# Will this change to a Trainium2 kernel pass its check?

The kernel runs 3 model parts in a row (qformer, siglip, santa) on the 8 cores of one Trainium2 chip. It is written with Tile and Bass and kept as a source tree under src/, which a build step joins into one file. The check builds it, runs it in the instruction-level simulator with the race detector on, and compares the outputs with a reference. The source before the change passes.

## The change

~~~diff
--- a/src/common/arena.py
+++ b/src/common/arena.py
@@ -2,7 +2,7 @@
 BF16, F32 = mybir.dt.bfloat16, mybir.dt.float32
 ZONES = {
     "const": 5120,
-    "vec": 23552,
+    "vec": 26624,
     "act": 21760,
     "a0": 22528,
     "a1": 22528,
--- a/src/common/matmul.py
+++ b/src/common/matmul.py
@@ -15,6 +15,13 @@
         rows = slice(base, base + in_.shape[0])
         ins = s.kit.pe.transpose(out, in_, s.kit.consts.eye[rows, rows])
     return s.mark("pe", ins)
+def columns(s, bank, pieces, out):
+    kit = s.kit
+    for col, first, row in pieces:
+        spot = kit.f32(bank)[first : first + row.shape[1], col : col + 1]
+        ins = kit.pe.matmul(spot, row, kit.consts.ones[:, 0:1], start=True, stop=True)
+    made = s.mark("pe", ins)
+    return copy(s, "dve", out[:, :], kit.f32(bank)[:, : out.shape[1]], [made])
 def add_col(s, engine, out, in_, col, after=(), scale=None):
     if engine == "act":
         return s.op("act", after, s.kit.act.activation, out, in_, ACT.Identity, bias=col)
--- a/src/common/order.py
+++ b/src/common/order.py
@@ -1,7 +1,7 @@
 from contextlib import contextmanager
 ENGINES = ("pe", "act", "dve", "pool")
-RING = 4
-VECTORS = 5
+RING = 8
+VECTORS = 4
 class Lines:
     def __init__(self, tc):
         names = [*ENGINES, *(f"load{k}" for k in range(RING)), *(f"vec{k}" for k in range(VECTORS))]
--- a/src/qformer/close.py
+++ b/src/qformer/close.py
@@ -53,7 +53,7 @@
         flipped = flips(s, [(spots[t], plan.xn[:, 3 * i + t :: K]) for t in range(3)], ready)
         for t in range(3):
             k = slice(3 * i + t, 3 * i + t + 1)
-            gain, bias = columns[:, 0, k], columns[:, 1, k]
+            gain, bias = columns[:, k], columns[:, slice(K + k.start, K + k.stop)]
             marks.append(affine_col(s, engine, out[:, 3 * i + t, :], spots[t], gain, bias, [flipped]))
     return marks
 
--- a/src/qformer/cross.py
+++ b/src/qformer/cross.py
@@ -8,8 +8,8 @@
     s.wait("pe", *normed)
     for at, cols in ((out[:, 0:128], A), (out[LOW, 128:256], B)):
         done = chain(s, at, [(plan.w_cq[:, t, cols], plan.x1T[:, t, :]) for t in range(c.TILES)])
-    a = add_col(s, "dve", plan.cq_a[:, :], out[:, 0:128], plan.b_cq[:, 0:1], [done], scale=c.SCALE)
-    return a, add_col(s, "dve", plan.cq_b[:, :], out[LOW, 128:256], plan.b_cq[LOW, 1:2], scale=c.SCALE)
+    a = add_col(s, "dve", plan.cq_a[:, :], out[:, 0:128], plan.cols_cross[:, 0:1], [done], scale=c.SCALE)
+    return a, add_col(s, "dve", plan.cq_b[:, :], out[LOW, 128:256], plan.cols_cross[LOW, 1:2], scale=c.SCALE)
 def head(plan, h):
     if h < 2:
         at = slice(h * 64, (h + 1) * 64)
--- a/src/qformer/layer.py
+++ b/src/qformer/layer.py
@@ -1,14 +1,18 @@
 from src.common.exchange import gather, scatter
 from src.common.matmul import preload, warm
 from src.common.order import section
-from src.qformer import close, cross, fold, mlp, selfattn, source
+from src.qformer import close, cross, fold, mlp, scalars, selfattn, source
 from src.siglip import config as after
 ROWS = "R p n -> S p R n"
 FIRST = (6, 1)
 def self_attention(kit, plan, wires):
     consts = kit.consts
     with section(kit, "self_attention") as s:
-        warm(s, 9, 7)
+        warm(s, 7, 7)
+        biased = scalars.self_attention(s, plan, 6)
+        for engine in ("act", "dve"):
+            s.wait(engine, biased)
+        warm(s, 2, 7)
         turned = selfattn.turn(s, plan)
         scores, v_0, v_1 = selfattn.project(s, plan, turned)
         evacs = [source.turn(s, plan, 0, 2, "act")]
@@ -33,20 +37,24 @@
         s.banks([mixed[1]], 1)
         s.keep([marks[2]], plan.xs, plan.x, plan.xqT, plan.xsT, plan.w_q, plan.w_k, plan.w_v)
         s.keep([marks[2]], plan.q_a, plan.q_b, plan.k_a, plan.k_b)
-        s.keep([marks[2]], plan.v, plan.p, plan.pT, plan.b_q, plan.b_k, plan.b_v)
-        s.rest(plan.mem, plan.memT, *plan.soft.tensors, consts.eye, consts.zeros)
+        s.keep([marks[2]], plan.v, plan.p, plan.pT)
+        s.rest(plan.mem, plan.memT, plan.cols_self, *plan.soft.tensors, consts.eye, consts.zeros, consts.ones)
     wires.post("mix1", [gather(plan.all1[:, :, :], plan.mix1[:, :], ROWS)])
 def source_keys(kit, plan, wires, stream):
     with section(kit, "source_keys") as s:
         started = close.residual(s, FIRST, plan.b_o, plan.x)
-        a = source.keys(s, plan, 2)
-        s.op("pool", (), kit.pool.tensor_copy, plan.norm_a[:, :, :], plan.norm_a16[:, :, :])
+        biased = scalars.source(s, plan, 3)
+        a = source.keys(s, plan, 2, [biased])
         gate = s.gate(a)
+        normed = scalars.first_norm(s, plan, 7)
         s.keep([a], plan.ck_a)
         s.banks([a], 2)
-        s.keep([started], plan.x, plan.b_o, kit.consts.eye, kit.consts.ones)
+        s.banks([biased], 3)
+        s.banks([normed], 7)
+        s.keep([started], plan.x, plan.b_o, kit.consts.eye)
+        s.keep([normed], kit.consts.ones)
         s.banks([started], *FIRST)
-        s.rest(plan.memT, plan.w_ck, plan.b_ck, plan.norm_a, plan.norm_a16)
+        s.rest(plan.memT, plan.w_ck, plan.cols_source)
     stream.batch("vec1", gate)
     wires.swap("keys a", source.swap(plan, "keys a"))
 def first_close(kit, plan, wires, stream):
@@ -59,8 +67,11 @@
         projected = close.project(s, plan, FIRST, plan.mixT, plan.w_o)
         gate = s.gate(projected[1])
         evac = []
-        fill = lambda: evac.append(source.third_head(s, plan, 4, paired))
-        normed = close.norm(s, plan, FIRST, (0, 3), projected, plan.x1T, plan.norm_a, fill)
+        def fill():
+            evac.append(source.third_head(s, plan, 4, paired))
+            evac.append(scalars.cross(s, plan, 7))
+        normed = close.norm(s, plan, FIRST, (0, 3), projected, plan.x1T, plan.cols_a, fill)
+        s.banks(evac[1:], 7)
         out = evac[0]()
         s.keep(out[:1], plan.ck_b)
         s.keep(out[1:], plan.v_2)
@@ -69,8 +80,8 @@
         s.banks([normed[2]], 0)
         s.banks([normed[5]], 3)
         s.banks([normed[2], normed[5]], *FIRST)
-        s.rest(plan.mixT, plan.xn, plan.w_o, plan.w_ck, plan.w_cv, plan.w_2, plan.memT, plan.b_ck)
-        s.rest(plan.norm_a, *plan.stats.tensors, kit.consts.eye, kit.consts.power)
+        s.rest(plan.mixT, plan.xn, plan.w_o, plan.w_ck, plan.w_cv, plan.w_2, plan.memT, plan.cols_source)
+        s.rest(plan.cols_a, *plan.stats.tensors, kit.consts.eye, kit.consts.power, kit.consts.ones)
     stream.batch("vec2", gate)
     wires.swap("keys b", source.swap(plan, "keys b"))
 SCORES = (4, 5, 6, 7, 0, 1)
@@ -94,12 +105,11 @@
         s.keep([asked[1]], plan.cq_a, plan.cq_b)
         s.keep(exps, plan.cp, plan.soft.sm)
         s.keep([exps[1], tops[1]], plan.soft.nb)
-        s.rest(plan.x1T, plan.w_cq, plan.b_cq, plan.ck_a, plan.v_2, plan.w_cv, plan.memT, kit.consts.eye)
+        s.rest(plan.x1T, plan.w_cq, plan.cols_cross, plan.ck_a, plan.v_2, plan.w_cv, plan.memT, kit.consts.eye)
     wires.swap("values", source.swap(plan, "values"))
     return exps
 def cross_attention(kit, plan, wires, stream):
     with section(kit, "cross_attention") as s:
-        s.op("pool", (), kit.pool.tensor_copy, plan.norm_c[:, :, :], plan.norm_c16[:, :, :])
         scored = cross.scores(s, plan, SCORES, (2,), ())
         gate = s.gate(scored[1])
         exps = [cross.exponentials(s, plan, 1, SCORES, ())]
@@ -113,7 +123,7 @@
         third = cross.turn(s, plan, 2, 4, cross.spread(s, plan, 2, exps[1]))
         turned.append(third("dve"))
         marks.append(cross.mix(s, plan, CROSS_MIX, 2, turned[2]))
-        mixed = selfattn.finish_mix(s, CROSS_MIX, marks, plan.b_cv, plan.mix2)
+        mixed = selfattn.finish_mix(s, CROSS_MIX, marks, plan.cols_cross[:, 2:4], plan.mix2)
         preload(s, kit.ACT.Gelu_apprx_tanh)
         s.keep(mixed, plan.mix2)
         s.banks([mixed[0]], 5)
@@ -124,7 +134,7 @@
         s.banks([turned[2]], 4)
         s.keep([scored[1]], plan.cq_b, plan.ck_b)
         s.keep([marks[2]], plan.cv, plan.cpT)
-        s.rest(plan.cp, plan.b_cv, plan.norm_c, plan.norm_c16)
+        s.rest(plan.cp, plan.cols_cross)
         s.rest(*plan.soft.tensors, kit.consts.eye, kit.consts.zeros, kit.consts.spill)
     stream.batch("w_up", gate)
     wires.post("mix2", [gather(plan.all2[:, :, :], plan.mix2[:, :], ROWS)])
@@ -134,6 +144,7 @@
         close.residual_turned(s, rows, plan.b_co, plan.x1T)
         pack.turn(s, 2)
         mlp.start(s, plan, sums)
+        s.wait("pe", scalars.second_norm(s, plan, 3))
         warmed = warm(s, 7, 3)
         picked = close.pick(s, plan, plan.all2)
         gate = s.gate(picked[0])
@@ -145,7 +156,7 @@
         projected = close.project(s, plan, rows, plan.mixT, plan.w_co)
         gate = s.gate(projected[1])
         s.keep(projected, plan.w_co)
-        normed = close.norm(s, plan, rows, (2, 3), projected, plan.x2T, plan.norm_c, lambda: warm(s, 10, 5))
+        normed = close.norm(s, plan, rows, (2, 3), projected, plan.x2T, plan.cols_c, lambda: warm(s, 10, 5))
         hid = [mlp.up(s, plan, pack, 0, banks[0], normed), mlp.up(s, plan, pack, 1, banks[1])]
         mlp.residual(s, plan, sums)
         for m in range(2, 6):
@@ -160,7 +171,7 @@
         s.banks([out[1]], 7)
         s.banks([hid[5]], 5, 6, 0, 1, 3)
         s.rest(plan.x2T, plan.mixT, plan.xn, plan.w_up, plan.w_down, plan.hid)
-        s.rest(pack.cols, plan.norm_c, *plan.stats.tensors, consts.eye, consts.power, consts.eye4, consts.zeros, consts.spill)
+        s.rest(pack.cols, plan.cols_c, *plan.stats.tensors, consts.eye, consts.power, consts.eye4, consts.zeros, consts.spill)
         s.banks([hid[5]], 2)
     stream.batch("w_o a of siglip", gate)
     wires.post("parts", [scatter(plan.parts[:, :], plan.part[:, :], "R (S r) n -> S (R r) n")])
--- a/src/qformer/loads.py
+++ b/src/qformer/loads.py
@@ -1,38 +1,28 @@
-from src.common.stream import by_blocks, by_rows, column, row
+from src.common.stream import by_blocks, by_rows, row
 from src.qformer import config as c
 def early_vectors(kit, plan):
     ins = kit.ins
-    heads = lambda name, low=(0, 64): head_columns(getattr(plan, name), ins["qformer_" + name], low)
-    b_o = row(plan.b_o, ins["qformer_b_o"])
-    return [*heads("b_k", (0,)), *heads("b_q", (0,))], heads("b_v"), [*heads("b_ck"), b_o, *columns(ins, plan.norm_a16, "a")]
+    rows = lambda *names: [row(getattr(plan, name), ins["qformer_" + name]) for name in names]
+    return rows("b_k", "b_q", "b_v"), rows("b_o", "b_ck", "g_a", "b_a")
 def source(kit, plan):
     ins = kit.ins
     load = lambda order, name: order(name, getattr(plan, name), ins["qformer_" + name])
-    mem = ins["qformer_mem"]
     yield "x", plan.xs, [(plan.xs[:, :, :], ins["qformer_x"].rearrange("(i p) n -> p i n", p=128))]
     yield from (load(by_blocks, name) for name in ("w_k", "w_q", "w_v"))
-    yield "mem", plan.mem, [(plan.mem[:, i, :], mem[i * 128 : (i + 1) * 128, :]) for i in range(4)]
+    yield load(by_blocks, "mem")
     yield load(by_blocks, "w_ck")
     yield "w_o", plan.w_o, mix_rows(plan.w_o, ins["qformer_w_o"])
     yield load(by_blocks, "w_cv")
     yield load(by_blocks, "w_cq")
-    cols = [part for name in ("b_cq", "b_cv") for part in head_columns(getattr(plan, name), ins["qformer_" + name])]
-    yield "vec1", None, cols
+    yield "vec1", None, [row(getattr(plan, name), ins["qformer_" + name]) for name in ("b_cq", "b_cv")]
     yield "w_co", plan.w_co, mix_rows(plan.w_co, ins["qformer_w_co"])
     yield load(by_blocks, "w_up")
     yield load(by_rows, "w_down")
 def late_vectors(kit, plan, pack):
     ins = kit.ins
     yield from pack.load_flat("b_up", ins["qformer_b_up"])
-    for name in ("b_co", "b_down", "g_m", "b_m"):
+    for name in ("b_co", "b_down", "g_m", "b_m", "g_c", "b_c"):
         yield row(getattr(plan, name), ins["qformer_" + name])
-    yield from columns(ins, plan.norm_c16, "c")
-def head_columns(tensor, src, low=(0, 64)):
-    third = [(tensor, tensor[h : h + 64, 1:2], src[128:192].unsqueeze(1)) for h in low]
-    return [(tensor, tensor[:, 0:1], src[0:128].unsqueeze(1)), *third]
-def columns(ins, tensor, name):
-    for i, kind in enumerate("gb"):
-        yield column(tensor, tensor[:, i, :], ins[f"qformer_{kind}_{name}"])
 def mix_rows(dst, src):
     grouped = src.rearrange("(g j) n -> j g n", j=c.COLS)
     pairs = src.rearrange("(j h r) n -> h r j n", h=2, r=c.COLS)
--- a/src/qformer/plan.py
+++ b/src/qformer/plan.py
@@ -91,15 +91,14 @@
         }
     def vectors(self, kit):
         row = lambda n: ([1, n], BF16)
-        items = dict.fromkeys(("b_q", "b_k", "b_v", "b_cq", "b_ck", "b_cv"), ([128, 2], BF16))
-        items |= {name: row(c.DIM) for name in ("b_o", "b_co", "b_down")}
-        items |= dict.fromkeys(("norm_a16", "norm_c16"), ([128, 2, c.TILES], BF16))
-        items |= dict.fromkeys(("norm_a", "norm_c"), ([128, 2, c.TILES], F32))
+        items = {name: row(c.COLS) for name in ("b_q", "b_k", "b_v", "b_cq", "b_ck", "b_cv")}
+        items |= {name: row(c.DIM) for name in ("b_o", "b_co", "b_down", "g_a", "b_a", "g_c", "b_c")}
+        items |= {f"cols_{name}": ([128, n], F32) for name, n in (("self", 6), ("source", 2), ("a", 12), ("cross", 4), ("c", 12))}
         items |= dict.fromkeys(("g_m", "b_m"), ([32, c.DIM], BF16))
         at = 0
         for name, tensor in kit.line_up("vec", items, at).items():
             setattr(self, name, tensor)
-        at = 6 * 32 + 3 * 2 * c.DIM + 2 * 32 + 2 * 64 + 2 * 2 * c.DIM
+        at = 6 * 384 + 7 * 2 * c.DIM + 3 * 32 + 2 * 64 + 2 * 2 * c.DIM
         self.soft = Soft(kit, "qs", "vec", at, 128, 12)
         self.stats = Stats(kit, "qn", "vec", at + Soft.size(12), 128, 3)
         self.end = at + Soft.size(12) + Stats.size(3)
--- /dev/null
+++ b/src/qformer/scalars.py
@@ -0,0 +1,31 @@
+from src.common.matmul import columns
+from src.qformer import config as c
+def heads(*rows):
+    pieces = []
+    for i, row in enumerate(rows):
+        third = row[:, 128:192]
+        pieces += [(2 * i, 0, row[:, 0:128]), (2 * i + 1, 0, third), (2 * i + 1, 64, third)]
+    return pieces
+def norm(gain, bias):
+    return [(i * c.TILES + k, 0, row[:, k :: c.TILES]) for i, row in enumerate((gain, bias)) for k in range(c.TILES)]
+def self_attention(s, plan, bank):
+    done = columns(s, bank, heads(plan.b_q, plan.b_k, plan.b_v), plan.cols_self)
+    s.keep([done], plan.b_q, plan.b_k, plan.b_v)
+    return done
+def source(s, plan, bank):
+    done = columns(s, bank, heads(plan.b_ck), plan.cols_source)
+    s.keep([done], plan.b_ck)
+    return done
+def first_norm(s, plan, bank):
+    done = columns(s, bank, norm(plan.g_a, plan.b_a), plan.cols_a)
+    s.keep([done], plan.g_a, plan.b_a, plan.cols_a)
+    return done
+def cross(s, plan, bank):
+    done = columns(s, bank, heads(plan.b_cq, plan.b_cv), plan.cols_cross)
+    s.keep([done], plan.b_cq, plan.b_cv, plan.cols_cross)
+    return done
+def second_norm(s, plan, bank):
+    done = columns(s, bank, norm(plan.g_c, plan.b_c), plan.cols_c)
+    s.keep([done], plan.g_c, plan.b_c, plan.cols_c)
+    return done
+
--- a/src/qformer/selfattn.py
+++ b/src/qformer/selfattn.py
@@ -28,10 +28,10 @@
     xq, _ = pick(s, plan, turned)
     columns(q[:, 0:128], plan.w_q, A, plan.xqT, after=[xq])
     q_done = columns(q[LOW, 128:256], plan.w_q, B, plan.xqT)
-    k_a_out = add_col(s, "act", plan.k_a[:, :], k_a, plan.b_k[:, 0:1], [k_a_done])
-    k_b_out = add_col(s, "act", plan.k_b[:, :], k_b, plan.b_k[LOW, 1:2], [k_b_done])
-    add_col(s, "dve", plan.q_a[:, :], q[:, 0:128], plan.b_q[:, 0:1], [q_done], scale=c.SCALE)
-    q_out = add_col(s, "dve", plan.q_b[:, :], q[LOW, 128:256], plan.b_q[LOW, 1:2], scale=c.SCALE)
+    k_a_out = add_col(s, "act", plan.k_a[:, :], k_a, plan.cols_self[:, 2:3], [k_a_done])
+    k_b_out = add_col(s, "act", plan.k_b[:, :], k_b, plan.cols_self[LOW, 3:4], [k_b_done])
+    add_col(s, "dve", plan.q_a[:, :], q[:, 0:128], plan.cols_self[:, 0:1], [q_done], scale=c.SCALE)
+    q_out = add_col(s, "dve", plan.q_b[:, :], q[LOW, 128:256], plan.cols_self[LOW, 1:2], scale=c.SCALE)
     v = []
     for i in range(2):
         out = kit.f32(i)[:, 0:192]
@@ -68,7 +68,7 @@
             turned[h - 1] = copy(s, *turned[h - 1])
     turned[2] = copy(s, *turned[2])
     marks = [mix_head(s, MIX, plan.v, plan.pT, 2, h, [turned[h], *v_marks]) for h in range(3)]
-    return marks, turned, finish_mix(s, MIX, marks, plan.b_v, plan.mix1)
+    return marks, turned, finish_mix(s, MIX, marks, plan.cols_self[:, 4:6], plan.mix1)
 MIX = (6, 1)
 def mix_head(s, banks, v, p_turned, tiles, h, after):
     low, high = slice(0, 64), slice(64, 128)
--- a/src/qformer/source.py
+++ b/src/qformer/source.py
@@ -11,10 +11,10 @@
     moves = [(spots[:, k, i * 128 : (i + 1) * 128], plan.mem[:, m + i, 8 + k :: K]) for i in range(2) for k in range(3)]
     flipped = flips(s, moves, after)
     return lambda: copy(s, engine, plan.memT[:, 8:11, m * 128 : (m + 2) * 128], spots, [flipped])
-def keys(s, plan, bank):
+def keys(s, plan, bank, biased):
     out = s.kit.f32(bank)
     done = chain(s, out, [(plan.w_ck[:, t, 0:128], plan.memT[:, t, :]) for t in range(K)])
-    return add_col(s, "dve", plan.ck_a[:, 0, :], out, plan.b_ck[:, 0:1], [done])
+    return add_col(s, "dve", plan.ck_a[:, 0, :], out, plan.cols_source[:, 0:1], [done, *biased])
 def pair_weights(s, plan):
     pool = s.kit.pool
     s.op("pool", (), pool.tensor_copy, plan.w_2[:, :, 0:64], plan.w_ck[:, :, 128:192])
@@ -22,7 +22,7 @@
 def third_head(s, plan, bank, paired):
     out = s.kit.f32(bank)
     done = chain(s, out, [(plan.w_2[:, t, :], plan.memT[:, t, :]) for t in range(K)], [paired])
-    k_out = lambda: add_col(s, "act", plan.ck_b[:, 0, :], out[LOW, :], plan.b_ck[LOW, 1:2], [done])
+    k_out = lambda: add_col(s, "act", plan.ck_b[:, 0, :], out[LOW, :], plan.cols_source[LOW, 1:2], [done])
     return lambda: (k_out(), copy(s, "dve", plan.v_2[HIGH, :], out[HIGH, :], [done]))
 def turn_back(s, plan, bank):
     spots = s.kit.bf16(bank)[:, 0:256].rearrange("p (m n) -> p m n", m=4)
--- a/src/schedule.py
+++ b/src/schedule.py
@@ -65,7 +65,7 @@
         zeros = kit.consts.fill(s)
         kit.read_half("dve")
         read = s.op("dve", (), kit.dve.memset, three.own32[:, ds(kit.half["dve"], 1)], 0.0)
-        for line, loads in zip(("vec0", "vec3", "vec4"), early_vectors(kit, one)):
+        for line, loads in zip(("vec0", "vec3"), early_vectors(kit, one)):
             small(s, line, "act", loads)
         built = kit.consts.build(s)
         s.keep([preload(s, kit.ACT.Exp, [zeros])], kit.consts.spill)
~~~

## Review

The diff changes RING from 4 to 8 and VECTORS from 5 to 4 in src/common/order.py, and scalars.py relies on mark, keep and wait of a section. This look reads order.py from the top: what do keep, wait, banks and rest do, and how are the load and vec lines named and counted?

~~~text
$ cat -n src/common/order.py | sed -n '1,80p'
1	from contextlib import contextmanager
2	ENGINES = ("pe", "act", "dve", "pool")
3	RING = 4
4	VECTORS = 5
5	class Lines:
6	    def __init__(self, tc):
7	        names = [*ENGINES, *(f"load{k}" for k in range(RING)), *(f"vec{k}" for k in range(VECTORS))]
8	        self.semaphores = {name: tc.alloc_semaphore(name) for name in names}
9	        self.gate, self.opened = tc.alloc_semaphore("gate"), 0
10	def whole(tensor):
11	    return tensor[tuple(slice(None) for _ in tensor.shape)]
12	class Section:
13	    def __init__(self, kit, lines, done):
14	        self.kit, self.lines, self.done = kit, lines, done
15	        self.count, self.reached = {}, {}
16	        self.engines = {"pe": kit.pe, "act": kit.act, "dve": kit.dve, "pool": kit.pool, "sp": kit.sp}
17	    def mark(self, line, ins, by=1):
18	        ins.then_inc(self.lines[line], by)
19	        self.count[line] = self.count.get(line, 0) + by
20	        return line, self.count[line]
21	    def wait(self, engine, *marks):
22	        for mark in marks:
23	            line, n = mark
24	            if self.reached.get((engine, line), 0) < n:
25	                self.engines[engine].wait_ge(self.lines[line], n)
26	                self.reached[engine, line] = n
27	    def op(self, engine, after, call, *args, **kwargs):
28	        self.wait(engine, *after)
29	        return self.mark(engine, call(*args, **kwargs))
30	    def gate(self, *marks):
31	        self.wait("pool", *marks)
32	        lines = self.kit.lines
33	        self.kit.pool.nop().then_inc(lines.gate, 1)
34	        lines.opened += 1
35	        return lines.opened
36	    def keep(self, marks, *tensors):
37	        for line, n in marks:
38	            self.done.setdefault((self.lines[line], n), []).extend(whole(t) for t in tensors)
39	    def rest(self, *tensors):
40	        self.keep([*self.count.items()], *tensors)
41	    def banks(self, marks, *numbers):
42	        self.keep(marks, *(self.kit.arena.banks[k] for k in numbers))
43	@contextmanager
44	def section(kit, name):
45	    done = {}
46	    with kit.tc.tile_critical(name=name, done=done):
47	        s = Section(kit, kit.lines.semaphores, done)
48	        yield s
49	        s.rest()
~~~

Lines 17-42 showed it: mark returns a line and a count, wait emits wait_ge on the section's count, keep files tensors under a reached mark, rest takes the last count of each line, banks keeps arena banks; names come from RING and VECTORS at line 7. The new columns function of the diff sits in matmul.py: which waits do transpose, copy, add_col and chain there emit?

~~~text
$ cat -n src/common/matmul.py | sed -n '1,75p'
1	from concourse import mybir
2	ALU = mybir.AluOpType
3	ACT = mybir.ActivationFunctionType
4	def chain(s, out, pairs, after=(), start=True, stop=True, each=None):
5	    s.wait("pe", *after)
6	    last = len(pairs) - 1
7	    for i, (lhs_t, rhs) in enumerate(pairs):
8	        if each:
9	            s.wait("pe", each[i])
10	        ins = s.kit.pe.matmul(out, lhs_t, rhs, start=start and i == 0, stop=stop and i == last)
11	    return s.mark("pe", ins)
12	def flips(s, moves, after=(), base=0):
13	    s.wait("pe", *after)
14	    for out, in_ in moves:
15	        rows = slice(base, base + in_.shape[0])
16	        ins = s.kit.pe.transpose(out, in_, s.kit.consts.eye[rows, rows])
17	    return s.mark("pe", ins)
18	def add_col(s, engine, out, in_, col, after=(), scale=None):
19	    if engine == "act":
20	        return s.op("act", after, s.kit.act.activation, out, in_, ACT.Identity, bias=col)
21	    call = s.engines[engine].tensor_scalar
22	    if scale is None:
23	        return s.op(engine, after, call, out, in_, col, None, ALU.add)
24	    return s.op(engine, after, call, out, in_, col, scale, ALU.add, ALU.mult)
25	def preload(s, func, after=()):
26	    spill = s.kit.consts.spill[:, :]
27	    return s.op("act", after, s.kit.act.activation, spill, s.kit.consts.zeros[:, 0:1], func)
28	def warm(s, n, bank):
29	    kit = s.kit
30	    for _ in range(n):
31	        ins = kit.pe.matmul(kit.f32(bank), kit.consts.zeros[:, :128], kit.consts.zeros[:, :], start=True, stop=True)
32	    return s.mark("pe", ins)
33	def affine_col(s, engine, out, in_, gain, bias, after=()):
34	    if engine == "act":
35	        return s.op("act", after, s.kit.act.activation, out, in_, ACT.Identity, bias=bias, scale=gain)
36	    return s.op(engine, after, s.engines[engine].tensor_scalar, out, in_, gain, bias, ALU.mult, ALU.add)
37	def copy(s, engine, out, in_, after=(), scale=None):
38	    if scale is not None and engine != "act":
39	        return s.op(engine, after, s.engines[engine].tensor_scalar, out, in_, scale, None, ALU.mult)
40	    if engine == "act":
41	        return s.op("act", after, s.kit.act.activation, out, in_, ACT.Copy, scale=1.0 if scale is None else scale)
42	    return s.op(engine, after, s.engines[engine].tensor_copy, out, in_)
~~~

The layer.py hunks of the diff insert columns into sections on banks 6, 3, 7, 7 and 3. Which instructions stand before and after the insertion in self_attention, and which banks are named there?

~~~text
$ cat -n src/qformer/layer.py | sed -n '1,80p'
1	from src.common.exchange import gather, scatter
2	from src.common.matmul import preload, warm
3	from src.common.order import section
4	from src.qformer import close, cross, fold, mlp, selfattn, source
5	from src.siglip import config as after
6	ROWS = "R p n -> S p R n"
7	FIRST = (6, 1)
8	def self_attention(kit, plan, wires):
9	    consts = kit.consts
10	    with section(kit, "self_attention") as s:
11	        warm(s, 9, 7)
12	        turned = selfattn.turn(s, plan)
13	        scores, v_0, v_1 = selfattn.project(s, plan, turned)
14	        evacs = [source.turn(s, plan, 0, 2, "act")]
15	        exps, v_1 = selfattn.soften(s, plan, scores, v_1)
16	        def fill(h):
17	            if h == 0:
18	                evacs.append(source.turn_rest(s, plan, 0, 3, "dve"))
19	            if h == 2:
20	                evacs.append(source.turn(s, plan, 1, 7, "dve"))
21	        marks, _, mixed = selfattn.mix(s, plan, exps, (v_0, v_1), fill)
22	        out = [evac() for evac in evacs]
23	        later = [
24	            source.turn(s, plan, 2, 4, "act"),
25	            source.turn(s, plan, 3, 0, "dve"),
26	            source.turn_rest(s, plan, 2, 5, "act"),
27	        ]
28	        out += [evac() for evac in later]
29	        for mark, bank in zip(out, (2, 3, 7, 4, 0, 5)):
30	            s.banks([mark], bank)
31	        s.keep(mixed, plan.mix1)
32	        s.banks([mixed[0]], 6)
33	        s.banks([mixed[1]], 1)
34	        s.keep([marks[2]], plan.xs, plan.x, plan.xqT, plan.xsT, plan.w_q, plan.w_k, plan.w_v)
35	        s.keep([marks[2]], plan.q_a, plan.q_b, plan.k_a, plan.k_b)
36	        s.keep([marks[2]], plan.v, plan.p, plan.pT, plan.b_q, plan.b_k, plan.b_v)
37	        s.rest(plan.mem, plan.memT, *plan.soft.tensors, consts.eye, consts.zeros)
38	    wires.post("mix1", [gather(plan.all1[:, :, :], plan.mix1[:, :], ROWS)])
39	def source_keys(kit, plan, wires, stream):
40	    with section(kit, "source_keys") as s:
41	        started = close.residual(s, FIRST, plan.b_o, plan.x)
42	        a = source.keys(s, plan, 2)
43	        s.op("pool", (), kit.pool.tensor_copy, plan.norm_a[:, :, :], plan.norm_a16[:, :, :])
44	        gate = s.gate(a)
45	        s.keep([a], plan.ck_a)
46	        s.banks([a], 2)
47	        s.keep([started], plan.x, plan.b_o, kit.consts.eye, kit.consts.ones)
48	        s.banks([started], *FIRST)
49	        s.rest(plan.memT, plan.w_ck, plan.b_ck, plan.norm_a, plan.norm_a16)
50	    stream.batch("vec1", gate)
51	    wires.swap("keys a", source.swap(plan, "keys a"))
52	def first_close(kit, plan, wires, stream):
53	    with section(kit, "first_pick") as s:
54	        picked = close.pick(s, plan, plan.all1)
55	        s.keep(picked, plan.mixT)
56	        s.rest(plan.all1)
57	    with section(kit, "first_close") as s:
58	        paired = source.pair_weights(s, plan)
59	        projected = close.project(s, plan, FIRST, plan.mixT, plan.w_o)
60	        gate = s.gate(projected[1])
61	        evac = []
62	        fill = lambda: evac.append(source.third_head(s, plan, 4, paired))
63	        normed = close.norm(s, plan, FIRST, (0, 3), projected, plan.x1T, plan.norm_a, fill)
64	        out = evac[0]()
65	        s.keep(out[:1], plan.ck_b)
66	        s.keep(out[1:], plan.v_2)
67	        s.banks(out, 4)
68	        s.keep([normed[2], normed[5]], plan.x1T)
69	        s.banks([normed[2]], 0)
70	        s.banks([normed[5]], 3)
71	        s.banks([normed[2], normed[5]], *FIRST)
72	        s.rest(plan.mixT, plan.xn, plan.w_o, plan.w_ck, plan.w_cv, plan.w_2, plan.memT, plan.b_ck)
73	        s.rest(plan.norm_a, *plan.stats.tensors, kit.consts.eye, kit.consts.power)
74	    stream.batch("vec2", gate)
75	    wires.swap("keys b", source.swap(plan, "keys b"))
76	SCORES = (4, 5, 6, 7, 0, 1)
77	CROSS_MIX = (5, 6)
78	def cross_start(kit, plan, wires):
79	    with section(kit, "cross_start") as s:
80	        asked = cross.queries(s, plan, 2, ())
~~~

Those lines showed that the first section has warm on bank 7, turn and project before mix; bank 6 is used by mix and filed at line 32. RING and VECTORS name semaphores, so a missing name is a hazard. Where are vec lines, load lines, RING, VECTORS, consts.ones and the spans of norm_c used?

~~~text
$ grep -rnE 'RING|VECTORS|"vec|vec[0-9{]|load\{|small\(|\.ones|early_vectors|late_vectors|line_up|norm_[ac]\b|\.end\b' src
src/schedule.py:11:from src.qformer.loads import early_vectors
src/schedule.py:12:from src.qformer.loads import late_vectors as qformer_vectors
src/schedule.py:16:from src.santa.loads import late_vectors as santa_vectors
src/schedule.py:21:from src.siglip.loads import late_vectors as siglip_vectors
src/schedule.py:29:        two = SiglipPlan(kit, one.end)
src/schedule.py:30:        three = SantaPlan(kit, two.end)
src/schedule.py:62:    return [*loads[:at], ("vec2", None, vectors), *loads[at:]]
src/schedule.py:68:        for line, loads in zip(("vec0", "vec3", "vec4"), early_vectors(kit, one)):
src/schedule.py:69:            small(s, line, "act", loads)
src/common/norm.py:10:        self.tensors = list(kit.line_up(zone, {f"{name}_{k}": f32(n) for k, n in sizes}, at).values())
src/common/kit.py:15:        self.place, self.line_up = self.arena.place, self.arena.line_up
src/common/arena.py:5:    "vec": 23552,
src/common/arena.py:36:    def line_up(self, zone, items, at=0):
src/common/stream.py:1:from src.common.order import RING, section
src/common/stream.py:13:                if name.startswith("vec"):
src/common/stream.py:20:                    line = f"load{self.turn % RING}"
src/common/stream.py:30:def small(s, line, queue, loads):
src/common/order.py:3:RING = 4
src/common/order.py:4:VECTORS = 5
src/common/order.py:7:        names = [*ENGINES, *(f"load{k}" for k in range(RING)), *(f"vec{k}" for k in range(VECTORS))]
src/common/consts.py:7:        at = kit.line_up(
src/common/consts.py:22:        self.eye, self.eye4, self.ones, self.ones4, self.fold, self.power, *rest = at.values()
src/common/consts.py:24:        self.close = (self.ones, self.eye, self.power)
src/common/consts.py:25:        self.quarter = (self.ones4, self.eye4)
src/common/consts.py:29:        s.op("dve", (), dve.memset, self.ones[:, :], 1.0)
src/common/consts.py:30:        s.op("dve", (), dve.memset, self.ones4[:, :], 0.25)
src/common/consts.py:33:        s.keep([rows], self.power, self.ones, self.ones4)
src/common/vectors.py:10:        self.rows = kit.place(f"{name}_rows", "vec", at, [n, 128])
src/common/vectors.py:11:        self.cols = kit.place(f"{name}_cols", "vec", at + 256, [128, n], F32)
src/common/softmax.py:8:        placed = kit.line_up(zone, {f"{name}_{k}": ([rows, n], F32) for k in ("nb", "sm", "rc")}, at)
src/qformer/layer.py:43:        s.op("pool", (), kit.pool.tensor_copy, plan.norm_a[:, :, :], plan.norm_a16[:, :, :])
src/qformer/layer.py:47:        s.keep([started], plan.x, plan.b_o, kit.consts.eye, kit.consts.ones)
src/qformer/layer.py:49:        s.rest(plan.memT, plan.w_ck, plan.b_ck, plan.norm_a, plan.norm_a16)
src/qformer/layer.py:50:    stream.batch("vec1", gate)
src/qformer/layer.py:63:        normed = close.norm(s, plan, FIRST, (0, 3), projected, plan.x1T, plan.norm_a, fill)
src/qformer/layer.py:73:        s.rest(plan.norm_a, *plan.stats.tensors, kit.consts.eye, kit.consts.power)
src/qformer/layer.py:74:    stream.batch("vec2", gate)
src/qformer/layer.py:102:        s.op("pool", (), kit.pool.tensor_copy, plan.norm_c[:, :, :], plan.norm_c16[:, :, :])
src/qformer/layer.py:127:        s.rest(plan.cp, plan.b_cv, plan.norm_c, plan.norm_c16)
src/qformer/layer.py:142:        s.rest(plan.x1T, plan.b_co, plan.b_down, consts.ones, consts.eye, consts.ones4, consts.zeros)
(76 lines in all)
~~~

This look follows the last hunk, src/schedule.py: which of vec0 to vec4 does small mark, and where are the qformer and siglip loads started?

~~~text
$ cat -n src/schedule.py | sed -n '1,80p'
1	from concourse import mybir
2	from concourse.bass import ds
3	from src.common.arena import Arena
4	from src.common.consts import Consts
5	from src.common.exchange import Exchange
6	from src.common.kit import Kit
7	from src.common.matmul import preload
8	from src.common.order import section
9	from src.common.stream import Stream, small
10	from src.qformer import layer as qformer
11	from src.qformer.loads import early_vectors
12	from src.qformer.loads import late_vectors as qformer_vectors
13	from src.qformer.loads import source as qformer_source
14	from src.qformer.plan import Plan as QformerPlan
15	from src.santa import layer as santa
16	from src.santa.loads import late_vectors as santa_vectors
17	from src.santa.loads import source as santa_source
18	from src.santa.plan import Plan as SantaPlan
19	from src.santa.plan import constants as santa_constants
20	from src.siglip import layer as siglip
21	from src.siglip.loads import late_vectors as siglip_vectors
22	from src.siglip.loads import source as siglip_source
23	from src.siglip.plan import Plan as SiglipPlan
24	def run(tc, ins, outs):
25	    with tc.nc.sbuf_tensor("slab", [128, Arena.total()], mybir.dt.uint8):
26	        kit = Kit(tc, ins, outs, tc.nc.sbuf_base - Arena.total())
27	        kit.consts = Consts(kit)
28	        one = QformerPlan(kit)
29	        two = SiglipPlan(kit, one.end)
30	        three = SantaPlan(kit, two.end)
31	        loads = [*qformer_source(kit, one), *siglip_source(kit, two), *santa_source(kit, three)]
32	        vectors = [*qformer_vectors(kit, one, two.pack), *siglip_vectors(kit, two), *santa_vectors(kit, three)]
33	        stream = Stream(kit, between(loads, vectors, "w_co"))
34	        wires = Exchange(kit, one.posts())
35	        start(kit, one, two, three)
36	        stream.batch("w_o")
37	        qformer.self_attention(kit, one, wires)
38	        qformer.source_keys(kit, one, wires, stream)
39	        qformer.first_close(kit, one, wires, stream)
40	        qformer.cross_start(kit, one, wires)
41	        qformer.cross_attention(kit, one, wires, stream)
42	        qformer.feed_forward(kit, one, wires, stream, two.pack)
43	        qformer.hand_over(kit, one, wires, stream)
44	        wires.close()
45	        wires = Exchange(kit, two.posts(one))
46	        qformer.rows_out(kit, one, wires)
47	        siglip.attend(kit, two, wires, stream, one.all_xn0T)
48	        siglip.feed_forward(kit, two, wires, stream, one.all_y0)
49	        qformer.output(kit, one)
50	        siglip.hand_over(kit, two, wires, stream, three)
51	        wires.close()
52	        wires = Exchange(kit, three.posts(two))
53	        siglip.rows_out(kit, two, wires)
54	        santa.columns(kit, three, wires, two.all_xn3T)
55	        santa.attend(kit, three, wires)
56	        siglip.output(kit, two)
57	        santa.finish(kit, three, wires, two.x2_cols)
58	        wires.close()
59	        santa.output(kit, three)
60	def between(loads, vectors, name):
61	    at = [load[0] for load in loads].index(name) + 1
62	    return [*loads[:at], ("vec2", None, vectors), *loads[at:]]
63	def start(kit, one, two, three):
64	    with section(kit, "start") as s:
65	        zeros = kit.consts.fill(s)
66	        kit.read_half("dve")
67	        read = s.op("dve", (), kit.dve.memset, three.own32[:, ds(kit.half["dve"], 1)], 0.0)
68	        for line, loads in zip(("vec0", "vec3", "vec4"), early_vectors(kit, one)):
69	            small(s, line, "act", loads)
70	        built = kit.consts.build(s)
71	        s.keep([preload(s, kit.ACT.Exp, [zeros])], kit.consts.spill)
72	        two.pack.clear(s)
73	        blank = s.op("pool", [built], kit.pool.memset, three.all_y2[:, :, :], 0.0)
74	        s.keep([blank], three.all_y2)
75	        s.wait("pool", read)
76	        santa_constants(s, three)
~~~

Lines 33 and 60-76 showed vec0, vec3 and vec4 for early loads and a vec2 entry inserted after w_co; line 36 opens the stream up to w_o before self_attention. The grep pointed to src/common/stream.py lines 13-30. How does batch order DMAs against the gate and the ring lines, and who files their marks?

~~~text
$ cat -n src/common/stream.py | sed -n '1,62p'
1	from src.common.order import RING, section
2	class Stream:
3	    def __init__(self, kit, loads):
4	        self.kit, self.todo, self.turn = kit, list(loads), 0
5	    def batch(self, until, gate=None):
6	        kit = self.kit
7	        with section(kit, "stream") as s:
8	            if gate is not None:
9	                kit.sp.wait_ge(kit.lines.gate, gate)
10	            name, vectors = None, {}
11	            while name != until:
12	                name, tensor, parts = self.todo.pop(0)
13	                if name.startswith("vec"):
14	                    vectors.setdefault(name, []).extend(t for t, _, _ in parts)
15	                    for _, dst, src in parts:
16	                        s.mark(name, kit.sp.dma_start(dst, src), 16)
17	                    continue
18	                marks = []
19	                for dst, src in parts:
20	                    line = f"load{self.turn % RING}"
21	                    self.turn += 1
22	                    if s.count.get(line):
23	                        s.wait("sp", (line, s.count[line]))
24	                    marks.append(s.mark(line, kit.sp.dma_start(dst, src), 16))
25	                s.keep(marks, tensor)
26	            for line, tensors in vectors.items():
27	                s.keep([(line, s.count[line])], *unique(tensors))
28	def unique(tensors):
29	    return {id(tensor): tensor for tensor in tensors}.values()
30	def small(s, line, queue, loads):
31	    for _, dst, src in loads:
32	        mark = s.mark(line, s.engines[queue].dma_start(dst, src), 16)
33	    s.keep([mark], *unique(tensor for tensor, _, _ in loads))
34	def by_rows(name, tensor, src):
35	    return name, tensor, [(tensor[:, :, :], src.rearrange("(k p) n -> p k n", p=128))]
36	def by_blocks(name, tensor, src):
37	    return name, tensor, [(tensor[:, :, :], src.rearrange("(p k) n -> p k n", p=128))]
38	def column(tensor, dst, src):
39	    return tensor, dst, src.rearrange("(p k) -> p k", p=128)
40	def row(tensor, src, at=0):
41	    rows, n = tensor.shape[0], src.shape[0]
42	    src = src.unsqueeze(0)
43	    return tensor, tensor[:, at : at + n], src if rows == 1 else src.to_broadcast([rows, n])
~~~

The diff alters the rows, the order and the end offset in the vectors method of src/qformer/plan.py. Which offsets do the other zones give there, and what shapes and element types do their tiles have?

~~~text
$ cat -n src/qformer/plan.py | sed -n '1,80p'
1	from src.common.arena import BF16, F32
2	from src.common.norm import Stats
3	from src.common.softmax import Soft
4	from src.qformer import config as c
5	class Plan:
6	    def __init__(self, kit):
7	        bf = lambda *shape: (list(shape), BF16)
8	        lay = kit.line_up
9	        for name, tensor in lay(
10	            "act",
11	            {
12	                "xs": bf(128, 2, c.DIM),
13	                "x": bf(128, c.DIM),
14	                "xqT": bf(128, c.TILES, c.HALF),
15	                "w_q": bf(128, c.TILES, c.COLS),
16	                "w_k": bf(128, c.TILES, c.COLS),
17	                "w_v": bf(128, c.TILES, c.COLS),
18	                "xsT": bf(128, c.TILES, c.POSITIONS),
19	                "q_a": bf(128, c.HALF),
20	                "q_b": bf(64, c.HALF),
21	                "k_a": bf(128, c.POSITIONS),
22	                "k_b": bf(64, c.POSITIONS),
23	                "v": bf(128, 2, c.COLS),
24	                "p": bf(128, c.HEADS, c.POSITIONS),
25	                "pT": bf(128, c.HEADS * 2, c.HALF),
26	            },
27	        ).items():
28	            setattr(self, name, tensor)
29	        wide = {"cp": bf(128, c.HEADS, c.SOURCE), "cpT": bf(128, c.HEADS * 8, c.HALF)}
30	        self.cp, self.cpT = lay("act", wide, at=3 * c.DIM * 2).values()
31	        self.mem = kit.place("mem", "a0", 0, [128, 4, c.SOURCE_DIM])
32	        after = {"memT": bf(128, c.SOURCE_TILES, c.OWN), "w_2": bf(128, c.SOURCE_TILES, 128), "v_2": bf(128, c.OWN)}
33	        self.memT, self.w_2, self.v_2 = lay("a1", after).values()
34	        self.w_ck, self.w_cv, self.w_o, self.w_co = lay(
35	            "a2",
36	            {
37	                "w_ck": bf(128, c.SOURCE_TILES, c.COLS),
38	                "w_cv": bf(128, c.SOURCE_TILES, c.COLS),
39	                "w_o": bf(128, c.TILES, c.DIM),
40	                "w_co": bf(128, c.TILES, c.DIM),
41	            },
42	        ).values()
43	        self.w_up, self.w_down = lay("a3", {"w_up": bf(128, c.TILES, c.HIDDEN), "w_down": bf(128, c.TILES, c.DIM)}).values()
44	        self.ck_a, self.ck_b, self.cv = lay(
45	            "kv", {"ck_a": bf(128, 2, c.OWN), "ck_b": bf(64, 2, c.OWN), "cv": bf(128, 8, c.COLS)}
46	        ).values()
47	        self.w_cq, self.mixT, self.xn, self.x1T, self.x2T, self.hid, self.cq_a, self.cq_b = lay(
48	            "row",
49	            {
50	                "w_cq": bf(128, c.TILES, c.COLS),
51	                "mixT": bf(128, c.TILES, c.HALF),
52	                "xn": bf(128, c.DIM),
53	                "x1T": bf(128, c.TILES, c.HALF),
54	                "x2T": bf(128, c.TILES, c.HALF),
55	                "hid": bf(128, c.TILES, c.HALF),
56	                "cq_a": bf(128, c.HALF),
57	                "cq_b": bf(64, c.HALF),
58	            },
59	        ).values()
60	        self.rows, self.wide = lay("act", {"rows0": ([32, c.DIM], F32), "wide0": bf(32, c.NEXT)}, at=12288).values()
61	        self.wire(kit)
62	        self.vectors(kit)
63	    def wire(self, kit):
64	        bf = lambda *shape: (list(shape), BF16)
65	        placed = kit.line_up(
66	            "wire",
67	            {
68	                "mix1": bf(128, c.COLS),
69	                "all1": bf(128, 8, c.COLS),
70	                "mix2": bf(128, c.COLS),
71	                "all2": bf(128, 8, c.COLS),
72	                "part": bf(128, c.DIM),
73	                "parts": bf(128, c.DIM),
74	                "xn0T": bf(128, 32 * c.NEXT // 128),
75	                "all_xn0T": bf(128, 8, 32 * c.NEXT // 128),
76	                "y0": bf(32, c.DIM),
77	                "all_y0": bf(128, 2, c.DIM),
78	            },
79	        )
80	        for name, tensor in placed.items():
~~~

The diff raises the vec zone from 23552 to 26624 bytes in src/common/arena.py and columns uses kit.f32(bank) banks of that arena. How does line_up round sizes, what is the total of the zones, and do banks cover 512 F32 columns?

~~~text
$ cat -n src/common/arena.py | sed -n '1,60p'
1	from concourse import mybir
2	BF16, F32 = mybir.dt.bfloat16, mybir.dt.float32
3	ZONES = {
4	    "const": 5120,
5	    "vec": 23552,
6	    "act": 21760,
7	    "a0": 22528,
8	    "a1": 22528,
9	    "a2": 26880,
10	    "a3": 18432,
11	    "a4": 9216,
12	    "kv": 7168,
13	    "row": 11264,
14	    "wire": 33792,
15	    "out": 4096,
16	}
17	class Arena:
18	    def __init__(self, nc, slab):
19	        self.nc, self.base, self.at = nc, slab, {}
20	        offset = 0
21	        for name, size in ZONES.items():
22	            self.at[name] = (offset, size)
23	            offset += size
24	        self.size = offset
25	        self.banks = [nc.alloc_psum_tensor(f"bank{i}", [128, 512], F32) for i in range(8)]
26	    @staticmethod
27	    def total():
28	        return sum(ZONES.values())
29	    def place(self, name, zone, at, shape, dtype=BF16):
30	        start, size = self.at[zone]
31	        need = mybir.dt.size(dtype)
32	        for n in shape[1:]:
33	            need *= n
34	        assert at % 32 == 0 and at + need <= size, (name, zone, at, need, size)
35	        return self.nc.alloc_sbuf_tensor_at(name, list(shape), dtype, offset=self.base + start + at)
36	    def line_up(self, zone, items, at=0):
37	        placed = {}
38	        for name, (shape, dtype) in items.items():
39	            placed[name] = self.place(name, zone, at, shape, dtype)
40	            need = mybir.dt.size(dtype)
41	            for n in shape[1:]:
42	                need *= n
43	            at += (need + 31) // 32 * 32
44	        return placed
45	    def f32(self, bank):
46	        return self.banks[bank][:, :]
47	    def bf16(self, bank):
48	        return self.banks[bank][:, :].bitcast(BF16)
~~~

The layer.py hunks reach cross_start, cross_attention and feed_forward. Which marks precede the new second_norm on bank 3, and what tiles do the sections up to second_start rest?

~~~text
$ cat -n src/qformer/layer.py | sed -n '78,150p'
78	def cross_start(kit, plan, wires):
79	    with section(kit, "cross_start") as s:
80	        asked = cross.queries(s, plan, 2, ())
81	        third = source.turn_back(s, plan, 3)
82	        scored = cross.scores(s, plan, SCORES, (0, 1), [asked[1]])
83	        evacs = [source.values(s, plan, 0, 0, "act"), source.values(s, plan, 2, 1, "dve")]
84	        tops = [cross.peaks(s, plan, h, SCORES, scored[2 * h : 2 * h + 2]) for h in range(2)]
85	        exps = cross.exponentials(s, plan, 0, SCORES, tops[:1])
86	        out = [evac() for evac in evacs]
87	        s.keep([*out, third], plan.cv)
88	        s.banks(out[:1], 0)
89	        s.banks(out[1:], 1)
90	        s.banks([asked[1]], 2)
91	        s.banks([third], 3)
92	        s.banks(exps[1:], 4, 5)
93	        s.banks(tops[1:], 6, 7)
94	        s.keep([asked[1]], plan.cq_a, plan.cq_b)
95	        s.keep(exps, plan.cp, plan.soft.sm)
96	        s.keep([exps[1], tops[1]], plan.soft.nb)
97	        s.rest(plan.x1T, plan.w_cq, plan.b_cq, plan.ck_a, plan.v_2, plan.w_cv, plan.memT, kit.consts.eye)
98	    wires.swap("values", source.swap(plan, "values"))
99	    return exps
100	def cross_attention(kit, plan, wires, stream):
101	    with section(kit, "cross_attention") as s:
102	        s.op("pool", (), kit.pool.tensor_copy, plan.norm_c[:, :, :], plan.norm_c16[:, :, :])
103	        scored = cross.scores(s, plan, SCORES, (2,), ())
104	        gate = s.gate(scored[1])
105	        exps = [cross.exponentials(s, plan, 1, SCORES, ())]
106	        first = cross.turn(s, plan, 0, 2, cross.spread(s, plan, 0, ()))
107	        tops = cross.peaks(s, plan, 2, SCORES, scored)
108	        turned = [first("act")]
109	        exps.append(cross.exponentials(s, plan, 2, SCORES, [tops]))
110	        second = cross.turn(s, plan, 1, 3, cross.spread(s, plan, 1, exps[0]))
111	        turned.append(second("dve"))
112	        marks = [cross.mix(s, plan, CROSS_MIX, h, turned[h]) for h in range(2)]
113	        third = cross.turn(s, plan, 2, 4, cross.spread(s, plan, 2, exps[1]))
114	        turned.append(third("dve"))
115	        marks.append(cross.mix(s, plan, CROSS_MIX, 2, turned[2]))
116	        mixed = selfattn.finish_mix(s, CROSS_MIX, marks, plan.b_cv, plan.mix2)
117	        preload(s, kit.ACT.Gelu_apprx_tanh)
118	        s.keep(mixed, plan.mix2)
119	        s.banks([mixed[0]], 5)
120	        s.banks([mixed[1]], 6)
121	        s.banks([exps[1][1]], 0, 1, 7)
122	        s.banks([turned[0]], 2)
123	        s.banks([turned[1]], 3)
124	        s.banks([turned[2]], 4)
125	        s.keep([scored[1]], plan.cq_b, plan.ck_b)
126	        s.keep([marks[2]], plan.cv, plan.cpT)
127	        s.rest(plan.cp, plan.b_cv, plan.norm_c, plan.norm_c16)
128	        s.rest(*plan.soft.tensors, kit.consts.eye, kit.consts.zeros, kit.consts.spill)
129	    stream.batch("w_up", gate)
130	    wires.post("mix2", [gather(plan.all2[:, :, :], plan.mix2[:, :], ROWS)])
131	def feed_forward(kit, plan, wires, stream, pack):
132	    consts, rows, sums, banks = kit.consts, (0, 1), (4, 7), (5, 6, 0, 1, 2, 3)
133	    with section(kit, "second_start") as s:
134	        close.residual_turned(s, rows, plan.b_co, plan.x1T)
135	        pack.turn(s, 2)
136	        mlp.start(s, plan, sums)
137	        warmed = warm(s, 7, 3)
138	        picked = close.pick(s, plan, plan.all2)
139	        gate = s.gate(picked[0])
140	        s.keep(picked, plan.mixT, plan.all2)
141	        s.banks([warmed], *rows, *sums, 3)
142	        s.rest(plan.x1T, plan.b_co, plan.b_down, consts.ones, consts.eye, consts.ones4, consts.zeros)
143	    stream.batch("w_v of siglip", gate)
144	    with section(kit, "feed_forward") as s:
145	        projected = close.project(s, plan, rows, plan.mixT, plan.w_co)
146	        gate = s.gate(projected[1])
147	        s.keep(projected, plan.w_co)
148	        normed = close.norm(s, plan, rows, (2, 3), projected, plan.x2T, plan.norm_c, lambda: warm(s, 10, 5))
149	        hid = [mlp.up(s, plan, pack, 0, banks[0], normed), mlp.up(s, plan, pack, 1, banks[1])]
150	        mlp.residual(s, plan, sums)
~~~

The lines read, with the diff, show that vec lines are named at most vec3 after the change, place rejects a tile beyond its zone, and banks are 512 F32 wide. Open hazards: bank 6 reused before the vector engine's copy, SBUF total, the shape of ones, zone fit. The diff hunk in src/qformer/selfattn.py follows bank 6: which banks do turn, project and soften write, and after which waits?

~~~text
$ cat -n src/qformer/selfattn.py | sed -n '1,80p'
1	from concourse.bass import ds
2	from src.common.matmul import add_col, chain, copy, flips
3	from src.common.softmax import expo, inverse, peak, share
4	from src.qformer import config as c
5	K = c.TILES
6	A, B = slice(0, 128), slice(128, 192)
7	LOW = slice(0, 64)
8	def turn(s, plan):
9	    marks = []
10	    for bank in (0, 1):
11	        tiles = s.kit.bf16(bank)[:, : 3 * 256]
12	        spots = tiles.rearrange("p (k i n) -> p k i n", k=3, i=2)
13	        flipped = flips(s, [(spots[:, k, i, :], plan.xs[:, i, 3 * bank + k :: K]) for k in range(3) for i in range(2)])
14	        out = plan.xsT[:, 3 * bank : 3 * bank + 3, :].rearrange("p k n -> p (k n)")
15	        marks.append(copy(s, "dve", out, tiles, [flipped]))
16	    return marks
17	def pick(s, plan, turned):
18	    half = s.kit.half["dve"]
19	    xq = copy(s, "dve", plan.xqT[:, :, :], plan.xsT[:, :, ds(half * c.HALF, c.HALF)], turned)
20	    return xq, copy(s, "dve", plan.x[:, :], plan.xs[:, ds(half, 1), :].squeeze(1))
21	def project(s, plan, turned):
22	    kit = s.kit
23	    q, k_a, k_b = kit.f32(2), kit.f32(3)[:, 0:256], kit.f32(4)[LOW, 0:256]
24	    def columns(out, w, cols, x, **more):
25	        return chain(s, out, [(w[:, t, cols], x[:, t, :]) for t in range(K)], **more)
26	    k_a_done = columns(k_a, plan.w_k, A, plan.xsT, each=[turned[0]] * 3 + [turned[1]] * 3)
27	    k_b_done = columns(k_b, plan.w_k, B, plan.xsT)
28	    xq, _ = pick(s, plan, turned)
29	    columns(q[:, 0:128], plan.w_q, A, plan.xqT, after=[xq])
30	    q_done = columns(q[LOW, 128:256], plan.w_q, B, plan.xqT)
31	    k_a_out = add_col(s, "act", plan.k_a[:, :], k_a, plan.b_k[:, 0:1], [k_a_done])
32	    k_b_out = add_col(s, "act", plan.k_b[:, :], k_b, plan.b_k[LOW, 1:2], [k_b_done])
33	    add_col(s, "dve", plan.q_a[:, :], q[:, 0:128], plan.b_q[:, 0:1], [q_done], scale=c.SCALE)
34	    q_out = add_col(s, "dve", plan.q_b[:, :], q[LOW, 128:256], plan.b_q[LOW, 1:2], scale=c.SCALE)
35	    v = []
36	    for i in range(2):
37	        out = kit.f32(i)[:, 0:192]
38	        done = chain(s, out, [(plan.xsT[:, t, i * 128 : (i + 1) * 128], plan.w_v[:, t, :]) for t in range(K)])
39	        v.append((out, done))
40	        if i == 0:
41	            scores = score(s, plan, q_out, k_a_out, k_b_out)
42	    v_0 = copy(s, "dve", plan.v[:, 0, :], v[0][0], [v[0][1]])
43	    return scores, v_0, v[1]
44	def score(s, plan, q, k_a, k_b):
45	    out = [s.kit.f32(bank)[:, 0:256] for bank in (5, 6, 7)]
46	    parts = (slice(0, 64), slice(64, 128))
47	    marks = [chain(s, out[h], [(plan.q_a[at, :], plan.k_a[at, :])], [q, k_a]) for h, at in enumerate(parts)]
48	    marks.append(chain(s, out[2], [(plan.q_b[:, :], plan.k_b[:, :])], [k_b]))
49	    return [*zip(out, marks)]
50	def soften(s, plan, scores, v_1):
51	    soft, p = plan.soft, plan.p
52	    tops = [peak(s, soft, slice(h, h + 1), scores[h][0], [scores[h][1]]) for h in range(3)]
53	    exps = [expo(s, soft, h, p[:, h, :], scores[h][0], [tops[h]]) for h in range(3)]
54	    v_out = copy(s, "act", plan.v[:, 1, :], v_1[0], [v_1[1]])
55	    return exps, v_out
56	def mix(s, plan, exps, v_marks, fill):
57	    kit, soft, p = s.kit, plan.soft, plan.p
58	    banks, engines, turned = (4, 0, 5), ("dve", "dve", "act"), []
59	    for h in range(3):
60	        done = inverse(s, soft, slice(h, h + 1), [exps[h]])
61	        shared = share(s, "dve", soft, h, p[:, h, :], [done])
62	        tiles = kit.bf16(banks[h])[:, 0:256]
63	        moves = [(tiles[:, kt * 128 : (kt + 1) * 128], p[:, h, kt * 128 : (kt + 1) * 128]) for kt in range(2)]
64	        flipped = flips(s, moves, [shared])
65	        fill(h)
66	        turned.append((engines[h], plan.pT[:, 2 * h : 2 * h + 2, :].rearrange("p k n -> p (k n)"), tiles, [flipped]))
67	        if h:
68	            turned[h - 1] = copy(s, *turned[h - 1])
69	    turned[2] = copy(s, *turned[2])
70	    marks = [mix_head(s, MIX, plan.v, plan.pT, 2, h, [turned[h], *v_marks]) for h in range(3)]
71	    return marks, turned, finish_mix(s, MIX, marks, plan.b_v, plan.mix1)
72	MIX = (6, 1)
73	def mix_head(s, banks, v, p_turned, tiles, h, after):
74	    low, high = slice(0, 64), slice(64, 128)
75	    first, second = s.kit.f32(banks[0]), s.kit.f32(banks[1])
76	    whole = [(first[(low, high)[h], 0:128], slice(0, 128))] if h < 2 else [(second[low, 0:64], low), (second[high, 0:64], high)]
77	    s.wait("pe", *after)
78	    for spot, positions in whole:
79	        done = chain(s, spot, [(v[:, t, h * 64 : (h + 1) * 64], p_turned[:, tiles * h + t, positions]) for t in range(tiles)])
80	    return done
~~~

Bank 6 is closed: lines 10, 23, 33-34, 37, 41 and 45-47 of selfattn.py show turn on banks 0 and 1, project on 2, 3 and 4 and again on 0 and 1, and score on bank 6 after add_col marks of the vector engine that follow its copy. The vec zone is open, since the changed rows enlarge Plan.vectors while siglip and santa start at one.end and two.end. Which items and sizes fill the rest of vec, and what shape has ones?

~~~text
$ grep -rnE '"ones"|self\.end|, "vec"|\("vec"|items \|?= |row = lambda|^        at = |[^_]at \+= |^(DIM|NEXT|HIDDEN|COLS|TILES|HEADS)\b|def size|dict.fromkeys' src
src/common/norm.py:12:    def size(chunks):
src/common/norm.py:45:        at += width
src/common/arena.py:43:            at += (need + 31) // 32 * 32
src/common/stream.py:13:                if name.startswith("vec"):
src/common/consts.py:7:        at = kit.line_up(
src/common/consts.py:12:                "ones": row,
src/common/vectors.py:10:        self.rows = kit.place(f"{name}_rows", "vec", at, [n, 128])
src/common/vectors.py:11:        self.cols = kit.place(f"{name}_cols", "vec", at + 256, [128, n], F32)
src/common/vectors.py:13:    def size(rows):
src/common/softmax.py:12:    def size(n):
src/qformer/cross.py:15:        at = slice(h * 64, (h + 1) * 64)
src/qformer/config.py:1:DIM = 768
src/qformer/config.py:2:TILES = DIM // 128
src/qformer/config.py:3:NEXT = DIM + 384
src/qformer/config.py:7:HEADS = 3
src/qformer/config.py:8:COLS = HEAD * HEADS
src/qformer/config.py:13:HIDDEN = 768
src/qformer/source.py:34:        at = slice((m + i) * 128, (m + i + 1) * 128)
src/qformer/plan.py:93:        row = lambda n: ([1, n], BF16)
src/qformer/plan.py:94:        items = dict.fromkeys(("b_q", "b_k", "b_v", "b_cq", "b_ck", "b_cv"), ([128, 2], BF16))
src/qformer/plan.py:95:        items |= {name: row(c.DIM) for name in ("b_o", "b_co", "b_down")}
src/qformer/plan.py:96:        items |= dict.fromkeys(("norm_a16", "norm_c16"), ([128, 2, c.TILES], BF16))
src/qformer/plan.py:97:        items |= dict.fromkeys(("norm_a", "norm_c"), ([128, 2, c.TILES], F32))
src/qformer/plan.py:98:        items |= dict.fromkeys(("g_m", "b_m"), ([32, c.DIM], BF16))
src/qformer/plan.py:99:        at = 0
src/qformer/plan.py:100:        for name, tensor in kit.line_up("vec", items, at).items():
src/qformer/plan.py:102:        at = 6 * 32 + 3 * 2 * c.DIM + 2 * 32 + 2 * 64 + 2 * 2 * c.DIM
src/qformer/plan.py:103:        self.soft = Soft(kit, "qs", "vec", at, 128, 12)
src/qformer/plan.py:104:        self.stats = Stats(kit, "qn", "vec", at + Soft.size(12), 128, 3)
src/qformer/plan.py:105:        self.end = at + Soft.size(12) + Stats.size(3)
src/santa/config.py:1:DIM = 2048
src/santa/config.py:2:TILES = DIM // 128
src/santa/config.py:5:HEADS = 16
src/santa/config.py:8:COLS = OWN * HEAD
src/santa/plan.py:32:        self.b, self.b_o, self.norm16, self.norm, self.own, self.own32 = lay("vec", rows, vec_at).values()
src/santa/plan.py:33:        self.soft = Soft(kit, "sa", "vec", vec_at + 2048, 128, 2)
src/build.py:68:        self.imports = list(dict.fromkeys([m for m, _, _ in self.names.values()] + list(self.modules.values())))
src/build.py:85:        at = f"{path_of(self.name)}:{getattr(n, 'lineno', 0)}"
src/siglip/config.py:1:DIM = 1152
src/siglip/config.py:2:TILES = DIM // 128
(51 lines in all)
~~~

The grep showed DIM 768 for qformer and 1152 for siglip, and that santa lines up vec items and a Soft at vec_at + 2048; the shape of row in consts.py it did not show. The vec zone fit stays open because Plan.end grows by 2304 + 4 * 1536 + 96 minus 192 and 64, while the zone gains 3072. Which items and offsets do the vec lines of src/siglip/plan.py take?

~~~text
$ grep -rnE 'vec|DIM|row|norm|Soft|Stats|Pack|Vectors|at =|end' src/siglip/plan.py
2:from src.common.norm import Stats
3:from src.common.softmax import Soft
4:from src.common.vectors import Pack
7:    def __init__(self, kit, vec_at):
12:            **lay("a2", {"s_w_o": bf(128, c.TILES, c.DIM)}),
14:            **lay("a0", {"s_w_down": bf(128, c.HIDDEN_TILES, c.DIM)}),
26:            **lay("kv", {"s_xn": bf(128, c.DIM), "hmT": bf(128, c.TILES, c.HALF), "s_hid": bf(128, c.HIDDEN_TILES, c.HALF)}),
27:            **lay("row", {"x": bf(128, c.ONCE), "x1": bf(128, c.DIM), "wide": bf(16, 2048)}),
29:                           "s_all_b": bf(128, c.HALF), "s_part": bf(128, c.DIM), "s_parts": bf(128, c.DIM)}, at=22080),
31:                           "y1_wide": bf(16, 2048), "y1": bf(32, c.DIM)}),
34:        self.all_y1 = kit.nc.dram_tensor("all_y1", [2, 8, 16, c.DIM], BF16)
35:        self.pack = Pack(kit, "pack", vec_at, c.PACKED)
36:        at = vec_at + Pack.size(sum(c.PACKED.values()))
37:        vectors = {"s_b_o": bf(1, c.DIM), "s_b_down": bf(1, c.DIM)}
38:        vectors |= {"s_norm_a16": bf(128, 2, c.TILES), "s_norm_a": ([128, 2, c.TILES], F32)}
39:        self.b_o, self.b_down, self.norm_a16, self.norm_a = lay("vec", vectors, at).values()
40:        at += 2 * 2 * c.DIM + 64 + 96
41:        self.soft = Soft(kit, "ss", "vec", at, 128, 4)
42:        self.stats = Stats(kit, "sn", "vec", at + Soft.size(4), 128, 6)
43:        self.end = at + Soft.size(4) + Stats.size(6)
~~~

The grep showed siglip placing in vec a Pack, two rows of 1152 BF16, norm tiles, a Soft and a Stats, with the end computed behind them; it did not show Pack.size, Stats.size or the santa items. The exact fit of the vec zone, the SBUF limit and the shape of ones therefore stay open. Does the check accept the changed kernel, with these places and the new copies?

## Verdict

1. The qformer's head bias columns and its columns for norms a and c no longer come by DMA; columns in matmul.py makes them from rows with matmuls, and a vector-engine copy waits for the mark.
2. self_attention, bank 6: selfattn.py 10, 23 and 37 use banks 0 to 4; score (45-48) writes bank 6 after waiting for q, a later vector-engine mark. Closed. Readers on act and dve wait for biased.
3. source_keys: add_col waits for biased; banks 3 and 7 are filed under their copies. first_close files bank 7 under evac[1]; PE waits for second_norm before warm on bank 3. Closed within the sections; tracking between sections was not read.
4. vec1 is now read in first_close. Its batch follows the gate of source_keys (layer.py 44-50), which needs no vec1 row, so no cycle is seen.
5. Names: vec0 to vec3 suffice. stream.py 20-24 waits before a ring line is reused within a batch, so eight lines raise each semaphore in order there. Closed.
6. Layout: the new end, 6 * 384 + 7 * 1536 + 3 * 32 + 2 * 64 + 3072, matches line_up's rounding of the items, so no overlap with Soft. Closed.
7. Weightiest risk, open: the vec zone gains 3072 bytes while the end grows by 8288, and place asserts the fit; SBUF's limit and santa's items were not read. The fit is a guess. The kernel likely passes.

Forecast: passes.

## The check

~~~text
tile_stack_qformer_siglip_santa.py: 40 modules, 1819 lines
Relative error of output 0 in the simulator: 4.841e-03
Relative error of output 1 in the simulator: 5.892e-03
Relative error of output 2 in the simulator: 6.663e-03
1 passed
~~~

## What the pass rests on

The check passed with relative errors of 4.841e-03, 5.892e-03 and 6.663e-03, so the vec fit and SBUF limit left open were accepted. The diff's columns function in src/common/matmul.py gives the copy one wait, the mark made of the tensor engine, and the five functions of scalars.py that call columns use it. What does the check report when that mark is no longer passed to the copy?

In columns of src/common/matmul.py, the mark made orders the vector engine's copy of the PSUM columns after the tensor engine's matmuls that write them. In self_attention the first copy reads bank 6, and the lines read show no earlier wait of the vector engine in that section. Without the mark, the copy can read bank 6 while or before the matmuls write it, so the kernel should fail, likely with a data race between tensor and vector engines.

~~~diff
--- a/src/common/matmul.py
+++ b/src/common/matmul.py
@@ -21,7 +21,7 @@
         spot = kit.f32(bank)[first : first + row.shape[1], col : col + 1]
         ins = kit.pe.matmul(spot, row, kit.consts.ones[:, 0:1], start=True, stop=True)
     made = s.mark("pe", ins)
-    return copy(s, "dve", out[:, :], kit.f32(bank)[:, : out.shape[1]], [made])
+    return copy(s, "dve", out[:, :], kit.f32(bank)[:, : out.shape[1]], [])
 def add_col(s, engine, out, in_, col, after=(), scale=None):
     if engine == "act":
         return s.op("act", after, s.kit.act.activation, out, in_, ACT.Identity, bias=col)
~~~

The race detector should report the copy's read of bank6 against a matmul's write in self_attention. If the copy runs before the bank is written, an uninitialized read may be reported first.

~~~text
tile_stack_qformer_siglip_santa.py: 40 modules, 1819 lines
E   concourse.bass_interp.WorkerRaceCondition: Worker process crashed during simulation: 1 (exit code 1), 2 (exit code 1), 3 (exit code 1), 4 (exit code 1), 5 (exit code 1), 6 (exit code 1), 7 (exit code 1), 8 (exit code 1)
E   Worker 1 raised bass_rust.PsumBankConflict: PSUM bank conflict (core 0): DVE READ(bank6) and the earlier PE WRITE(bank6) both use PSUM bank 6, partitions 0-31, and nothing orders them: the earlier instruction is PE instruction #14 and engine DVE is only synchronized with PE instructions through #0. Two engines may not access one 2048-byte PSUM bank within the same 32-partition quadrant at the same time, reads included and whether or not their bytes overlap (here partitions 0-127 on PE and 0-127 on DVE): the bank is one single-ported RAM per partition and the hardware does not arbitrate. On trn2 the NEFF runs to completion and NRT reports TRAINIUM_NC_ERROR_TYPE_PSUM_COLLISION (NRT_EXEC_COMPLETED_WITH_ERR, code 1004), a colliding read can return corrupted data and a colliding Activation or DVE write is mostly dropped; measured for every pairing of a PE write, an Activation read or write and a DVE read or write in one block, clean across quadrants and across banks. Order the two with a semaphore wait, or put them on different banks. (neuron-cc's scheduler fences such pairs, in a pas
E   Prior Instruction I-341 :  PE Matmult out=[dt.float32@bank6_set+4:[[512, 128], [1, 1]]] in=[dt.bfloat16@timed_kernel/ones_96_set:[[512, 1], [1, 1]], dt.bfloat16@timed_kernel/b_v_155_set:[[192, 1], [1, 128]]] start_tensor_calc=True stop_tensor_calc=True tile_size=(32, 128) tile_position=(0, 0)  layer=timed_kernel
E   Current Instruction I-344 : DVE TensorCopy wait:S[dve]>=9 out=[dt.float32@timed_kernel/cols_self_166_set:[[6, 128], [1, 6]]] in=[dt.float32@bank6_set:[[512, 128], [1, 6]]]  update:S[dve]++1 layer=timed_kernel
E   Prior WRITE AP: PhysicalAccessPattern(ap=[[512, 128], [1, 1]], offset=4, dtype=dt.float32, dynamic_ap_info=None, memref='bank6', memsetref='bank6_set', shape_register=None, bass_ap=None)
E   Current READ AP: PhysicalAccessPattern(ap=[[512, 128], [1, 6]], offset=0, dtype=dt.float32, dynamic_ap_info=None, memref='bank6', memsetref='bank6_set', shape_register=None, bass_ap=None)
E   Prior Instruction Traceback:
E     File "test_sim_stack_qformer_siglip_santa.py", line 1161, in test_tile_stack_qformer_siglip_santa
E       _rtest()
E     File "test_sim_stack_qformer_siglip_santa.py", line 867, in test_tile_stack_qformer_siglip_santa
E       _ret = tile_stack_qformer_siglip_santa_kernel(tc, ins, outs)
E     File "src/main.py:6, in tile_stack_qformer_siglip_santa_kernel
E       schedule__run(tc, ins, outs)
E     File "src/schedule.py:37, in schedule__run
E       qformer_layer__self_attention(kit, one, wires)
E     File "src/qformer/layer.py:12, in qformer_layer__self_attention
E       biased = qformer_scalars__self_attention(s, plan, 6)
E     File "src/qformer/scalars.py:12, in qformer_scalars__self_attention
E       done = common_matmul__columns(s, bank, qformer_scalars__heads(plan.b_q, plan.b_k, plan.b_v), plan.cols_self)
E     File "src/common/matmul.py:22, in common_matmul__columns
E       ins = kit.pe.matmul(spot, row, kit.consts.ones[:, 0:1], start=True, stop=True)
E   Current Instruction Traceback:
E     File "test_sim_stack_qformer_siglip_santa.py", line 1161, in test_tile_stack_qformer_siglip_santa
E       _rtest()
E     File "test_sim_stack_qformer_siglip_santa.py", line 867, in test_tile_stack_qformer_siglip_santa
E       _ret = tile_stack_qformer_siglip_santa_kernel(tc, ins, outs)
E     File "src/main.py:6, in tile_stack_qformer_siglip_santa_kernel
E       schedule__run(tc, ins, outs)
E     File "src/schedule.py:37, in schedule__run
E       qformer_layer__self_attention(kit, one, wires)
E     File "src/qformer/layer.py:12, in qformer_layer__self_attention
E       biased = qformer_scalars__self_attention(s, plan, 6)
E     File "src/qformer/scalars.py:12, in qformer_scalars__self_attention
E       done = common_matmul__columns(s, bank, qformer_scalars__heads(plan.b_q, plan.b_k, plan.b_v), plan.cols_self)
E     File "src/common/matmul.py:24, in common_matmul__columns
E       return common_matmul__copy(s, "dve", out[:, :], kit.f32(bank)[:, : out.shape[1]], [])
E     File "src/common/matmul.py:49, in common_matmul__copy
E       return s.op(engine, after, s.engines[engine].tensor_copy, out, in_)
E     File "src/common/order.py:29, in op
E       return self.mark(engine, call(*args, **kwargs))
E   (The other workers' errors are in this exception's `raised`, and on stderr.)
1 failed
~~~

## Why

In src/common/matmul.py, columns writes bias or norm columns into a PSUM bank with tensor-engine matmuls, marks the last one on semaphore pe, and passes that mark to the vector engine's copy. With the mark the check passed. With it removed, all eight workers crashed, and worker 1 reported PsumBankConflict on bank6, between a matmul reading b_v and the TensorCopy into cols_self. The reported pair lies in self_attention; the runs do not isolate the wait for the other four callers in scalars.py, nor the act and dve waits on biased, the ring of eight lines or the vec layout. Carry away: in these runs the vector-engine copy out of a PSUM bank held when it waited for the mark of the tensor-engine instructions that wrote what it reads, as in turn of selfattn.py, and columns failed without it.

Read before the verdict: src/common/order.py:1-80, src/common/matmul.py:1-75, src/qformer/layer.py:1-80, src/schedule.py:1-80, src/common/stream.py:1-62, src/qformer/plan.py:1-80, src/common/arena.py:1-60, src/qformer/layer.py:78-150, src/qformer/selfattn.py:1-80.
